# Will this change to a Trainium2 kernel pass its check?

The kernel runs 3 model parts in a row (olmo, olmoed, whisper) on the 8 cores of one Trainium2 chip. It is written with Tile and Bass and kept as a source tree under src/, which a build step joins into one file. The check builds it, runs it in the instruction-level simulator with the race detector on, and compares the outputs with a reference. The source before the change passes.

## The change

~~~diff
--- a/src/common/handover.py
+++ b/src/common/handover.py
@@ -1,14 +1,17 @@
 from src.common.isa import ALU, CORES
 def rows_to_all(k, rows, x):
     k.ex.swap(x[:], rows, "x", repeat="R (t b) c -> S (R t) (b c)", sizes={"b": 8})
-def sums_to_all(k, y, halves):
-    k.ex.swap(halves[:], y[:], "y", repeat="R p f -> S p R f")
-def add_halves(k, halves, x):
+def sums_to_all(k, y, halves, rows):
+    k.ex.swap(halves[0:rows], y[0:rows], "y", repeat="R p f -> S p R f")
+def sums_to_rank0(k, y, halves, rows):
+    k.nc.gpsimd.tensor_copy(halves[rows:, 0], y[rows:])
+    k.ex.to_rank0(halves[rows:], "y_rest")
+def add_halves(k, halves, x, ms, rows):
     die, w = CORES // 2, halves.shape[2]
-    add = lambda m: k.nc.vector.tensor_tensor(out=x[:, w * m : w * (m + 1)], in0=halves[:, m], in1=halves[:, die + m], op=ALU.add)
-    return [add(m) for m in range(die)][0]
-def store_slots(k, out, slots):
-    store(k, out.rearrange("(r t) (b c) -> (t b) r c", r=CORES, b=8), slots)
+    add = lambda m: k.nc.vector.tensor_tensor(out=x[rows, w * m : w * (m + 1)], in0=halves[rows, m], in1=halves[rows, die + m], op=ALU.add)
+    return [add(m) for m in ms]
+def store_slots(k, out, slots, queue=None):
+    store(k, out.rearrange("(r t) (b c) -> (t b) r c", r=CORES, b=8), slots, queue)
 def store(k, out, rows, queue=None):
     (queue or k.nc.scalar).dma_start(out=out, in_=rows)
 
--- a/src/common/products.py
+++ b/src/common/products.py
@@ -10,7 +10,8 @@
     for n, copy in enumerate(copies(k, letters)):
         ps, cols = bank(n), slice(width * n, width * (n + 1))
         product(ps[:], cols)
-        copy(out[:, cols], ps[:])
+        last = copy(out[:, cols], ps[:])
+    return last
 def transposes(k, ps, blocks, ident=None):
     for j, block in enumerate(blocks):
         k.nc.tensor.transpose(ps[:, j], block, k.c.ident[:] if ident is None else ident)
--- a/src/olmo/plan.py
+++ b/src/olmo/plan.py
@@ -25,8 +25,8 @@
         "y_own1": ([P, YW], F32),
         "ssq_all0": ([2 * CORES, P], F32),
         "ssq_all1": ([2 * CORES, P], F32),
+        "mix_all1": ([P, CORES, H, P],),
         "mix_all0": ([P, CORES, H, P],),
-        "mix_all1": ([P, CORES, H, P],),
     },
     sets=("ssq0", "ssq1", "mix0", "mix1"),
     reuse={
--- a/src/olmo/stages.py
+++ b/src/olmo/stages.py
@@ -127,8 +127,8 @@
     norm_and_add(k, 0, 2, k.tile("rows0", [P, CW])[:])
     rows_to_all(k, k.rows0[:], next_x)
     sent = k.ex.let_go(k.rows0[0:1, 0:1])
-    gate_up(k, 1, range(2, 6))
-    for t in range(6, 14):
+    gate_up(k, 1, range(2, 9))
+    for t in range(9, 14):
         k.fill.add(gate_up, k, 1, (t,))
     k.fill.add(second_hidden, k)
     down_units(k, 1, (6, 7), copies(k, "ADAD"))
--- a/src/olmoed/loads.py
+++ b/src/olmoed/loads.py
@@ -52,7 +52,8 @@
 def attention_loads(k):
     return [x for n in ("w_q", "w_k", "w_v") for x in head_loads(k, n)] + out_loads(k)
 def expert_loads(k):
-    return gate_up_loads(k, 0, ("w_gate",), (2, 3)) + gate_up_loads(k, 0, ("w_up",))
+    return gate_up_loads(k, 0, ("w_gate",), (2, 3)) + gate_up_loads(k, 1, ("w_up",), (0, 1, 2))
 def late_expert_loads(k):
-    return gate_up_loads(k, 0, ("w_gate",), (0, 1)) + gate_up_loads(k, 1, ("w_gate", "w_up"))
+    first = gate_up_loads(k, 0, ("w_up",)) + gate_up_loads(k, 0, ("w_gate",), (0, 1))
+    return first + gate_up_loads(k, 1, ("w_up",), (3,)) + gate_up_loads(k, 1, ("w_gate",))
 
--- a/src/olmoed/outproj.py
+++ b/src/olmoed/outproj.py
@@ -4,8 +4,9 @@
 def send_partial_rows(k):
     part = k.tile("part", [T, D], area="out", at=0)
     product = lambda ps, cols: contract(k, ps, lambda h: k.mixT[:, h], lambda h: k.w_o[h][:, cols], range(HL))
-    column_blocks(k, part, 512, "DADA", lambda n: k.turn([T, 512]), product)
+    last = column_blocks(k, part, 512, "DADA", lambda n: k.turn([T, 512]), product)
     k.ex.swap(k.parts, part[:], "parts", rearrange="R (S a) f -> S (R a) f")
+    return last
 def send_residual_rows(k):
     rows = k.tile("x2_rows", [TR * STEP, D], area="out", at=0)
     terms = [(t[:].rearrange("p a i -> p (a i)"), src) for t, src in ((k.own, k.x), (k.rowsel, k.parts))]
--- a/src/olmoed/plan.py
+++ b/src/olmoed/plan.py
@@ -24,12 +24,12 @@
     "cols": Span("rest", 38.75, 1),
 }
 TURN = (0, 1, 2, 3)
-TURN_LATER = (2, 3, 4, 0, 1)
+TURN_LATER = (4, 0, 1, 2, 3)
 BANK = {"warm": 5, "sums0": 6, "sums1": 7}
 def receive(k, before):
     k.st_every = before.ssq_all[0]
     k.parts, k.x2, k.x2_tile = flat(before.y_all1), flat(before.mix_all0), before.mix_all0
     k.hid_all = k.parts.rearrange("p (r f) -> p r f", r=TEAM)
 OVERFLOW = Phase("over_c", {"over_every": ([128, CORES, F],)}, sets=("over",))
-SUMS = Phase("hidden", {"halves": ([T, CORES, DT],)}, sets=("y",))
+SUMS = Phase("hidden", {"halves": ([T, CORES, DT],)}, sets=("y", "y_rest"))
 
--- a/src/olmoed/stages.py
+++ b/src/olmoed/stages.py
@@ -6,7 +6,7 @@
 from src.olmoed.config import DC, F, T
 from src.olmoed.constants import own_tokens, spread_expert_gain, spread_gates, spread_input_gain
 from src.olmoed.experts import exchange_hidden, gate_up_half, gather_tokens, hidden, token_rms
-from src.olmoed.loads import down_loads, expert_loads
+from src.olmoed.loads import down_loads, expert_loads, late_expert_loads
 from src.olmoed.plan import TURN_LATER
 from src.olmoed.outproj import send_partial_rows, send_residual_rows
 from src.olmoed.qkv import input_rms, project, transpose_x
@@ -32,16 +32,16 @@
     value_rows(k)
     k.fill.emit(2)
     raw_scores(k)
-    k.fill.emit(7)
-    k.banks.take_turns(TURN_LATER)
-    loads = expert_loads(k)
-    k.stream(loads)
+    k.stream(expert_loads(k))
+    k.fill.emit(3)
     norm_factors(k)
-    k.fill.emit(3)
     attend(k)
 def partial_rows(k):
-    send_partial_rows(k)
-    k.fill.emit(3)
+    sent = send_partial_rows(k)
+    k.fill.emit(1)
+    k.banks.take_turns(TURN_LATER)
+    k.stream(late_expert_loads(k), behind=sent)
+    k.fill.emit(4)
     spread_gates(k)
     spread_expert_gain(k)
     assign_slots(k)
--- a/src/schedule.py
+++ b/src/schedule.py
@@ -1,4 +1,4 @@
-from src.common.handover import add_halves, store, store_slots, sums_to_all
+from src.common.handover import add_halves, store, store_slots, sums_to_all, sums_to_rank0
 from src.common.isa import P
 from src.olmo import plan as olmo_plan
 from src.olmo import stages as olmo_stages
@@ -12,14 +12,12 @@
 from src.whisper import loads as whisper_loads
 from src.whisper import plan as whisper_plan
 from src.whisper import stages as whisper_stages
-from src.whisper.masks import masks_on_pool
-from src.whisper.vectors import vector_tiles
+from src.whisper.config import T as TEXT
 def run(olmo, olmoed, whisper):
-    for k in (olmoed, whisper):
-        k.tile("x", [P, D], area="x")
+    olmoed.tile("x", [P, D], area="x")
     run_olmo(olmo, olmoed)
     run_olmoed(olmo, olmoed, whisper)
-    run_whisper(whisper)
+    run_whisper(olmo, olmoed, whisper)
 def run_olmo(olmo, olmoed):
     with olmo.ex.phase(olmo_plan.PHASE, [*olmo_plan.PHASE.tiles(olmo), olmoed.x]):
         olmo_stages.start(olmo)
@@ -41,26 +39,29 @@
         olmoed_stages.partial_rows(olmoed)
         olmoed.stream(olmoed_loads.late_expert_loads(olmoed))
         olmoed_stages.finished_rows(olmoed)
-        store(olmo, olmo.out[0:P, :], olmoed.x[:])
         olmo_stages.last_rows(olmo)
         olmoed_stages.experts(olmoed)
 def run_olmoed(olmo, olmoed, whisper):
-    store_slots(olmo, olmo.out[P:, :], olmo.out_all)
     overflow(olmoed)
     with olmoed.ex.phase(olmoed_plan.SUMS, olmoed_plan.SUMS.tiles(olmoed)):
-        masks_on_pool(whisper)
-        vector_tiles(whisper)
+        whisper_stages.prepare(whisper)
         whisper.stream(whisper_loads.first_loads(whisper))
         down(olmoed)
-        sums_to_all(olmoed, olmoed.y, olmoed.halves)
-    arrived = add_halves(olmoed, olmoed.halves, whisper.x)
-    whisper.stream(whisper_loads.input_loads(whisper), behind=arrived)
-    store(olmoed, olmoed.out[:, :], whisper.x[:])
-def run_whisper(whisper):
+        sums_to_all(olmoed, olmoed.y, olmoed.halves, TEXT)
+        whisper_stages.start(whisper)
+        whisper.tile("x", [P, D], area="x")
+        *_, first = add_halves(olmoed, olmoed.halves, whisper.x, range(3), slice(0, TEXT))
+        whisper.stream(whisper_loads.input_loads(whisper), behind=first)
+        sums_to_rank0(olmoed, olmoed.y, olmoed.halves, TEXT)
+    add_halves(olmoed, olmoed.halves, whisper.x, (3,), slice(0, TEXT))
+    add_halves(olmoed, olmoed.halves, whisper.x, range(4), slice(TEXT, P))
+def run_whisper(olmo, olmoed, whisper):
     with whisper.ex.phase(whisper_plan.PHASE, whisper_stages.receive_buffers(whisper)):
-        whisper_stages.start(whisper)
         whisper_stages.self_attention_half(whisper)
         whisper_stages.cross_attention_half(whisper)
+        store(olmo, olmo.out[0:P, :], olmoed.x[:], whisper.nc.sync)
+        store_slots(olmo, olmo.out[P:, :], olmo.out_all, whisper.nc.sync)
+        store(olmoed, olmoed.out[:, :], whisper.x[:], whisper.nc.sync)
         whisper_stages.last_half(whisper)
     store(whisper, whisper.out[:, :], whisper.recf[:].rearrange("t r c -> t (r c)"), whisper.nc.sync)
 
--- a/src/whisper/layernorm.py
+++ b/src/whisper/layernorm.py
@@ -2,9 +2,7 @@
 from src.common.norms import inv_rms
 from src.common.products import keep_warm, transposes
 from src.whisper.config import COLS, D, EPS, KT, PAD, T
-from src.whisper.masks import build_perm
 from src.whisper.plan import PLAN
-from src.whisper.vectors import gain_bias_evac, gain_bias_rows
 EVAC = (("D", (0, 1, 2)), ("A", (3, 4)), ("D", (5, 6, 7)), ("A", (8, 9)))
 READY = (0, 3, 1, 4, 2, 5, 8, 6, 9, 7)
 def rstd_of(k, mv, tag):
@@ -39,11 +37,9 @@
         v.bn_stats(st[:, i, :], x[:, 320 * i:320 * (i + 1)])
     v.bn_aggr(mv[:], st[:])
     rstd = rstd_of(k, mv, "a")
-    build_perm(k)
     h = k.tile("h_a", [T, D], area="act")
     v.tensor_scalar(h[:], x, mv[:, 0:1], rstd[:], ALU.subtract, ALU.mult)
-    [gb] = gain_bias_evac(k, "a", gain_bias_rows(k, "a", "k0"))
-    return transpose_h(k, h, gb, k.perm[:], "a")
+    return transpose_h(k, h, k.gb_a, k.perm[:], "a")
 def residual_payload(k, ps, tag):
     pay = k.tile("pay_" + tag, [T, 86], F32, "act_m")
     pb = pay[:].bitcast(BF)[:, 0:COLS]
--- a/src/whisper/plan.py
+++ b/src/whisper/plan.py
@@ -6,8 +6,8 @@
     "early": Span("mid", 0, 64),
     "later": Span("low"),
     "act": Span("turn", 12),
-    "act_m": Span("turn", 0, 12),
-    "x": Span("rest", 0, 4),
+    "act_m": Span("turn", 0, 8),
+    "x": Span("turn", 8, 4),
     "const": Span("rest", 4, 4),
     "act_c": Span("rest", 8, 14),
     "recv": Span("rest", 22),
@@ -29,7 +29,7 @@
     sets=("mix", "x1", "maxima", "outputs", "mixA", "mixB", "x2", "down0", "down1", "rows"),
 )
 PLAN = {
-    "warm0": 6, "warm_a": 3, "qkvw": 4, "e3w": 14, "e4w": 17, "e5w": 2, "ln_m": 4,
+    "warm0": 26, "warm_a": 3, "qkvw": 4, "e3w": 14, "e4w": 17, "e5w": 2, "ln_m": 4,
     "e1": 14, "e2": 18, "ln_c": 3, "cq": 2, "per_pair": 2,
     "rescale_at": 5,
     "piece": 1280,
--- a/src/whisper/stages.py
+++ b/src/whisper/stages.py
@@ -6,31 +6,36 @@
 from src.whisper.cross_kv import CrossKV
 from src.whisper.layernorm import ln_gathered, ln_input
 from src.whisper.loads import down_loads, query_loads, value_loads
-from src.whisper.masks import copy_x_own, fills_on_pool, finish_masks
+from src.whisper.masks import build_perm, copy_x_own, fills_on_pool, finish_masks, masks_on_pool
 from src.whisper.mlp import mlp
 from src.whisper.plan import PHASE, PLAN
 from src.whisper.self_attn import project_qkv, self_attention, self_output
+from src.whisper.vectors import gain_bias_evac, gain_bias_rows, vector_tiles
 def receive_buffers(k):
     shared = PHASE.tiles(k)
     for t, n in ((k.recs_f, 3), (k.recmA, 1), (k.recmB, 2)):
         k.nc.gpsimd.memset(t[:, 8 * n * HALF:], 0.0)
     k.recs = k.recs_f[:, 0:24 * HALF].rearrange("p (r c) -> p r c", r=8)
     k.recd = (k.recd0[:], k.recd1[:])
-    k.nc.vector.memset(k.recf[:], 0.0)
+    k.nc.gpsimd.memset(k.recf[:, 1:], 0.0)
     return shared
+def prepare(k):
+    k.maps("gates")
+    masks_on_pool(k)
+    vector_tiles(k)
+    k.side = Side(k, "const")
+    build_perm(k)
+    finish_masks(k)
 def start(k):
     k.fill = Fill()
-    k.maps("gates")
-    k.nc.scalar.preload_act_table_set("natural_log_exp_and_others")
-    k.side = Side(k, "const")
+    keep_warm(k, PLAN["warm0"], "S1")
+    k.gb_a = gain_bias_evac(k, "a", gain_bias_rows(k, "a", "k0"))[0]
+def self_attention_half(k):
+    hT = ln_input(k)
     copy_x_own(k)
     fills_on_pool(k)
-    keep_warm(k, PLAN["warm0"], "S1")
     k.kv = CrossKV(k)
-def self_attention_half(k):
-    hT = ln_input(k)
     keep_warm(k, PLAN["warm_a"], "S1")
-    finish_masks(k)
     qkv = project_qkv(k, hT)
     keep_warm(k, PLAN["qkvw"], "S1", 256)
     self_attention(k, *qkv)
~~~

## Review

The diff reorders loads, banks and phases across three models. Where does src/olmoed/plan.py, named in the diff, place its areas, parts and the use of mix_all0?

~~~text
$ cat -n src/olmoed/plan.py | sed -n '1,40p'
1	from src.common.arena import Span
2	from src.common.exchange import Phase
3	from src.common.isa import CORES
4	from src.olmo.plan import flat
5	from src.olmoed.config import DT, F, T, TEAM
6	AREAS = {
7	    "gu0": Span("low"),
8	    "attn": Span("high"),
9	    "gu1": Span("mid", 0, 64, over=("attn",)),
10	    "const": Span("const", 5.75, 2.25),
11	    "early": Span("low", 0, 16, over=("gu0",)),
12	    "xT": Span("turn", 0, 4),
13	    "junk": Span("turn", 12, 4),
14	    "rows": Span("turn", 20, 4),
15	    "hidden": Span("turn", 0, 12, over=("xT",)),
16	    "over_a": Span("turn", 12, over=("junk", "rows")),
17	    "over_c": Span("turn", 0, 12, over=("xT", "hidden")),
18	    "tail": Span("turn", 12, over=("junk", "rows", "over_a")),
19	    "x": Span("rest", 0, 4),
20	    "slots": Span("rest", 22.5, 3.5),
21	    "out": Span("rest", 26, 4),
22	    "over_b": Span("rest", 26, 12.75, over=("out",)),
23	    "late": Span("rest", 26, 12.75, over=("out", "over_b")),
24	    "cols": Span("rest", 38.75, 1),
25	}
26	TURN = (0, 1, 2, 3)
27	TURN_LATER = (2, 3, 4, 0, 1)
28	BANK = {"warm": 5, "sums0": 6, "sums1": 7}
29	def receive(k, before):
30	    k.st_every = before.ssq_all[0]
31	    k.parts, k.x2, k.x2_tile = flat(before.y_all1), flat(before.mix_all0), before.mix_all0
32	    k.hid_all = k.parts.rearrange("p (r f) -> p r f", r=TEAM)
33	OVERFLOW = Phase("over_c", {"over_every": ([128, CORES, F],)}, sets=("over",))
34	SUMS = Phase("hidden", {"halves": ([T, CORES, DT],)}, sets=("y",))
~~~

src/olmoed/plan.py places parts in the earlier model's y_all1 and x2 in mix_all0, and gu1 over attn in mid 0 to 64. The diff swaps mix_all0 and mix_all1 in src/olmo/plan.py; in which area and order does that file place them?

~~~text
$ cat -n src/olmo/plan.py | sed -n '1,70p'
1	from src.common.arena import Span
2	from src.common.exchange import Phase
3	from src.common.isa import BF, CORES, F32, P
4	from src.olmo.config import CW, H, YW
5	AREAS = {
6	    "gate_up": Span("low"),
7	    "attn": Span("mid", 0, 12),
8	    "down": Span("mid", over=("attn",)),
9	    "x": Span("high", 0, 8),
10	    "xT": Span("high", 8, 8),
11	    "rope": Span("high", 16, 14),
12	    "rows": Span("high", 30, 2),
13	    "over": Span("turn"),
14	    "const": Span("const", 4.5, 1.25),
15	    "recv": Span("rest", 4, 18.5),
16	    "small": Span("rest", 30),
17	}
18	GU_BANKS = ((0, 1, 2, 3), (4, 5, 6, 7))
19	PHASE = Phase(
20	    "recv",
21	    {
22	        "y_all0": ([P, CORES, YW], F32),
23	        "y_all1": ([P, CORES, YW], F32),
24	        "y_own0": ([P, YW], F32),
25	        "y_own1": ([P, YW], F32),
26	        "ssq_all0": ([2 * CORES, P], F32),
27	        "ssq_all1": ([2 * CORES, P], F32),
28	        "mix_all0": ([P, CORES, H, P],),
29	        "mix_all1": ([P, CORES, H, P],),
30	    },
31	    sets=("ssq0", "ssq1", "mix0", "mix1"),
32	    reuse={
33	        "y0": "ssq0", "sums": "ssq0", "rows1": "ssq0", "y1": "ssq1", "part1": "ssq1",
34	        "part0": "mix0", "parts": "mix0", "hidden": "mix0", "x": "mix1", "x2": "mix1",
35	    },
36	)
37	def flat(t):
38	    t = t[:].rearrange("p r c -> p (r c)").bitcast(BF) if len(t.shape) == 3 else t[:].rearrange("p r h t -> p (r h t)")
39	    return t[:, 0 : CORES * CW]
40	def receive_again(k):
41	    k.part_all = [flat(k.mix_all0), flat(k.y_all0)]
42	    k.out_all = k.mix_all1[:].rearrange("p r h t -> p r (h t)")
43	DEPTH = 4
~~~

src/olmo/plan.py shows out_all is mix_all1, inside recv at rest 4 to 22.5, and the diff stores out_all only after cross_attention_half, while the whisper act_c area is rest 8 to 22. Which tiles use the const, act_c and act areas by name?

~~~text
$ grep -rnE '"act_c"|"act_m"|"act"|"const"|^(YW|CW|H|DH|HD|HL|T|DT|TR|STEP|TEAM|F|DC|D|KT|HALF|COLS|PAD)\b.* = |^[A-Z, ]+ = .*[0-9]|"small"' src
src/olmoed/down.py:4:HALF = DT // 2
src/olmoed/experts.py:46:    act, hid = k.tile("act", [128, F], F32, "late"), k.tile("hid", [128, F], area="late")
src/olmoed/config.py:2:T = 128
src/olmoed/config.py:3:D = 2048
src/olmoed/config.py:4:DC = D // CORES
src/olmoed/config.py:5:TR = T // CORES
src/olmoed/config.py:6:HL = 2
src/olmoed/config.py:7:HD = 128
src/olmoed/config.py:8:X = 32
src/olmoed/config.py:10:TEAM = 4
src/olmoed/config.py:12:DT = D // TEAM
src/olmoed/config.py:13:F = 512
src/olmoed/config.py:14:CAP = 32
src/olmoed/config.py:15:KT = D // 128
src/olmoed/config.py:16:EPS = 1e-05
src/olmoed/config.py:18:STEP = 7
src/olmoed/constants.py:8:    diagonal(g, k.tile("half_ident", [128, 128], area="const")[:], 0.5)
src/olmoed/constants.py:9:    triangle(g, k.tile("before", [128, 128], area="const")[:], 1.0, 0.0, lower=False, strict=True)
src/olmoed/constants.py:11:        k.tile("iota", [128, CAP], F32, "const")[:], pattern=[[1, CAP]], base=0, channel_multiplier=0,
src/olmoed/constants.py:14:    selector(g, k.tile("statsel", [2 * CORES, 2], F32, "const")[:], 2, fill=1.0 / D)
src/olmoed/constants.py:15:    g.tensor_copy(k.tile("all_k", [2 * CORES, T], F32, "const")[:], k.statsel[:, 1:2].to_broadcast([2 * CORES, T]))
src/olmoed/constants.py:16:    g.memset(k.tile("rowsel", [128, TR, STEP], area="const")[:], 0.0)
src/olmoed/constants.py:18:    g.memset(k.tile("own", [128, TR, STEP], area="const")[:], 0.0)
src/olmoed/constants.py:24:    k.nc.vector.tensor_copy(out=k.tile("ga", [128, KT], F32, "const")[:], in_=ps[:].rearrange("p h f -> p (h f)"))
src/olmoed/constants.py:28:    k.nc.vector.tensor_copy(out=k.tile("gm", [128, KT], F32, "const")[:], in_=ps[:].rearrange("p b f -> p (b f)"))
src/olmoed/plan.py:10:    "const": Span("const", 5.75, 2.25),
src/olmoed/plan.py:26:TURN = (0, 1, 2, 3)
src/olmoed/plan.py:28:BANK = {"warm": 5, "sums0": 6, "sums1": 7}
src/olmoed/plan.py:33:OVERFLOW = Phase("over_c", {"over_every": ([128, CORES, F],)}, sets=("over",))
src/olmoed/attention.py:8:TURNS = [T, 2 * HL, HALF]
src/whisper/cross_attn.py:27:    mloc = k.tile("mloc", [T, GH], F32, "act")
src/whisper/cross_attn.py:30:        S = {s: k.bank(f"S{s}", [128, 2, 512], name="sc_ps") for s in heads}
src/whisper/cross_attn.py:41:    k.tile("mb", [T, GH], area="const")
src/whisper/cross_attn.py:46:    theirs, top, a = k.tile("mb_r", [T, GH], area="const"), k.tile("top", [T, GH], F32, "const"), k.tile("a", [T, GH], F32, "const")
src/whisper/cross_attn.py:54:    A = k.tile("A", [128, GH, T], F32, "act_c")
src/whisper/cross_attn.py:59:    pT = k.tile("pT_c", [128, NKT, GH * T], area="act_c")
src/whisper/cross_attn.py:88:    oth, own = k.tile("oth", [128, GH, HALF], area="act"), k.tile("own", [128, GH, HALF], F32, "act")
src/whisper/cross_attn.py:92:    osum, rl = k.tile("osum", [128, GH, HALF], F32, "act"), k.tile("rl_c", [64, GH, HALF], F32, "act")
src/whisper/cross_attn.py:121:    nc.vector.tensor_tensor(k.tile("x2", [T, COLS], F32, "act_m")[:], yps[0:T, 0:COLS], k.x1r[:], ALU.add)
src/whisper/stages.py:25:    k.side = Side(k, "const")
(124 lines in all)
~~~

Where in src/common are Span and tile defined, since those decide which tiles wait on which earlier tiles at one place?

~~~text
$ grep -rnE 'def |class ' src/common
src/common/isa.py:14:def shards(columns="", rows="", vectors="", axes=ALL8):
src/common/isa.py:17:def bcast_mid(ap, n):
src/common/isa.py:19:def bcast_lead(ap, n):
src/common/products.py:2:def contract(k, out, lhsT, rhs, steps, first=True, last=True, **how):
src/common/products.py:6:def copies(k, letters):
src/common/products.py:9:def column_blocks(k, out, width, letters, bank, product):
src/common/products.py:14:def transposes(k, ps, blocks, ident=None):
src/common/products.py:17:def transposed(k, out, ps, blocks, copy, ident=None):
src/common/products.py:20:def identity_products(k, ps, blocks, first=True, last=True):
src/common/products.py:23:def row_on_all(k, ps, row, start=True, stop=True):
src/common/products.py:25:def spread_rows(k, ps, rows):
src/common/products.py:28:def keep_warm(k, n, bank, cols=512):
src/common/products.py:33:def keep_warm_in(k, n, ps):
src/common/handover.py:2:def rows_to_all(k, rows, x):
src/common/handover.py:4:def sums_to_all(k, y, halves):
src/common/handover.py:6:def add_halves(k, halves, x):
src/common/handover.py:10:def store_slots(k, out, slots):
src/common/handover.py:12:def store(k, out, rows, queue=None):
src/common/place.py:3:def own(k, n):
src/common/place.py:5:def of_member(k, n, team):
src/common/place.py:7:def of_team(k, n, team):
src/common/place.py:9:class Side:
src/common/place.py:10:    def __init__(self, k, area):
src/common/place.py:17:    def choose(self, out, first, second):
src/common/place.py:21:    def keep_on_first(self, out, src, factor):
src/common/place.py:23:    def clear_on_second(self, t, rows, tmp):
src/common/arena.py:8:class Span(NamedTuple):
src/common/arena.py:13:    def range(self):
src/common/arena.py:17:def check_areas(layer, spans):
src/common/arena.py:21:class Area:
src/common/arena.py:22:    def __init__(self, pool, name, span):
src/common/arena.py:26:    def tile(self, name, shape, dtype=BF, at=None):
src/common/arena.py:39:class Arena:
src/common/arena.py:40:    def __init__(self, tc, stack):
src/common/arena.py:43:    def areas(self, layer, spans):
src/common/arena.py:46:    def bank(self, i, shape, dtype=F32, name="ps"):
src/common/arena.py:48:class Banks:
src/common/arena.py:49:    def __init__(self, arena, names, turn):
src/common/arena.py:51:    def tile(self, at, shape, dtype=F32, name="ps"):
src/common/arena.py:53:    def next(self, shape, dtype=F32):
(116 lines in all)
~~~

A and pT_c are both in act_c (src/whisper/cross_attn.py:54-59), and placement is in src/common/arena.py. How does Area.tile pick offsets?

~~~text
$ cat -n src/common/arena.py | sed -n '1,60p'
1	from itertools import combinations, cycle
2	from typing import NamedTuple
3	from concourse import mybir
4	from src.common.isa import BF, F32, PSUM
5	KIB = 1024
6	ZONES = {"low": (0, 64), "mid": (64, 32), "high": (96, 32), "turn": (128, 32), "const": (160, 8), "rest": (168, 39.75)}
7	BANK_BYTES = 2048
8	class Span(NamedTuple):
9	    zone: str
10	    lo: float = 0
11	    size: float | None = None
12	    over: tuple = ()
13	    def range(self):
14	        start, whole = ZONES[self.zone]
15	        first = int((start + self.lo) * KIB)
16	        return first, first + int((whole - self.lo if self.size is None else self.size) * KIB)
17	def check_areas(layer, spans):
18	    for m, n in combinations(spans, 2):
19	        (a, b), (c, d) = spans[m].range(), spans[n].range()
20	        assert b <= c or d <= a or m in spans[n].over or n in spans[m].over, f"{layer}: areas {m} and {n} share bytes"
21	class Area:
22	    def __init__(self, pool, name, span):
23	        self.pool, self.name, self.places = pool, name, {}
24	        self.lo, self.hi = span.range()
25	        self.next = self.lo
26	    def tile(self, name, shape, dtype=BF, at=None):
27	        size = mybir.dt.size(dtype)
28	        for n in shape[1:]:
29	            size *= n
30	        size = -(-size // 32) * 32
31	        if at is not None:
32	            offset = self.lo + int(at * KIB)
33	        else:
34	            offset, room = self.places.setdefault(name, (self.next, size))
35	            assert size <= room, f"{name}: the first tile of this name was smaller"
36	            self.next = max(self.next, offset + room)
37	        assert self.lo <= offset and offset + size <= self.hi, f"{name}: area {self.name} is {offset + size - self.hi} bytes too small"
38	        return self.pool.tile(shape, dtype, name=name, tag=f"{name}_{offset}", offset=offset)
39	class Arena:
40	    def __init__(self, tc, stack):
41	        self.sbuf = stack.enter_context(tc.tile_pool(name="arena", bufs=1))
42	        self.psum = stack.enter_context(tc.tile_pool(name="banks", bufs=1, space=PSUM))
43	    def areas(self, layer, spans):
44	        check_areas(layer, spans)
45	        return {name: Area(self.sbuf, f"{layer}.{name}", span) for name, span in spans.items()}
46	    def bank(self, i, shape, dtype=F32, name="ps"):
47	        return self.psum.tile(shape, dtype, name=f"{name}_b{i}", tag=f"{name}_b{i}", offset=BANK_BYTES * i)
48	class Banks:
49	    def __init__(self, arena, names, turn):
50	        self.arena, self.names, self.turn = arena, names, cycle(turn)
51	    def tile(self, at, shape, dtype=F32, name="ps"):
52	        return self.arena.bank(self.names.get(at, at), shape, dtype, name)
53	    def next(self, shape, dtype=F32):
54	        return self.arena.bank(next(self.turn), shape, dtype)
55	    def take_turns(self, turn):
56	        self.turn = cycle(turn)
~~~

Area.tile packs the tiles given no at= in order of first use, at fixed offsets in one pool, so act_c grows up from rest 8. What are the values of YW, CW, H, GH, NKT and T, which whisper tiles are in act_c, and where are out_all, x2_tile and mix_all1 used?

~~~text
$ grep -rnE '^(YW|CW|H|GH|NKT|T|CORES|D|KT|COLS|HALF|PT)\b = |act_c|"x"|out_all|x2_tile|mix_all1' src
src/olmoed/down.py:4:HALF = DT // 2
src/olmoed/experts.py:20:            p.signal("emptied", out, [k.hT[n], banks[n], *([k.x2_tile, k.take, k.gm] if n == 3 else ())])
src/olmoed/config.py:2:T = 128
src/olmoed/config.py:3:D = 2048
src/olmoed/config.py:15:KT = D // 128
src/olmoed/plan.py:19:    "x": Span("rest", 0, 4),
src/olmoed/plan.py:31:    k.parts, k.x2, k.x2_tile = flat(before.y_all1), flat(before.mix_all0), before.mix_all0
src/whisper/cross_attn.py:54:    A = k.tile("A", [128, GH, T], F32, "act_c")
src/whisper/cross_attn.py:59:    pT = k.tile("pT_c", [128, NKT, GH * T], area="act_c")
src/whisper/config.py:2:T = 96
src/whisper/config.py:3:D = 1280
src/whisper/config.py:4:KT = 10
src/whisper/config.py:6:NKT = 6
src/whisper/config.py:7:COLS = 160
src/whisper/config.py:8:GH = 5
src/whisper/config.py:10:HALF = 48
src/whisper/mlp.py:21:    hid = k.tile("hid", [128, 5 * T + PAD], area="act_c")
src/whisper/mlp.py:34:        part = k.tile(f"part{h}", [T, 8, COLS // 2], area="act_c")
src/whisper/plan.py:10:    "x": Span("rest", 0, 4),
src/whisper/plan.py:12:    "act_c": Span("rest", 8, 14),
src/schedule.py:19:        k.tile("x", [P, D], area="x")
src/schedule.py:48:    store_slots(olmo, olmo.out[P:, :], olmo.out_all)
src/common/isa.py:10:CORES = 8
src/common/handover.py:3:    k.ex.swap(x[:], rows, "x", repeat="R (t b) c -> S (R t) (b c)", sizes={"b": 8})
src/common/rope.py:4:HALF = 64
src/olmo/stages.py:19:    k.mix_all, k.ssq_all = (k.mix_all0, k.mix_all1), (k.ssq_all0, k.ssq_all1)
src/olmo/stages.py:145:    norm_and_add(k, 1, 5, k.out_all[:, 0, :])
src/olmo/stages.py:146:    k.ex.to_rank0(k.out_all, "rows1")
src/olmo/config.py:2:T = 256
src/olmo/config.py:4:D = 2048
src/olmo/config.py:5:KT = D // P
src/olmo/config.py:6:CW = D // CORES
src/olmo/config.py:7:H = 2
src/olmo/config.py:15:YW = YC + 2
src/olmo/plan.py:9:    "x": Span("high", 0, 8),
src/olmo/plan.py:29:        "mix_all1": ([P, CORES, H, P],),
src/olmo/plan.py:34:        "part0": "mix0", "parts": "mix0", "hidden": "mix0", "x": "mix1", "x2": "mix1",
src/olmo/plan.py:42:    k.out_all = k.mix_all1[:].rearrange("p r h t -> p r (h t)")
src/olmo/loads.py:13:    k.x = [k.tile(f"x{i}", [P, D], area="x") for i in range(NT)]
src/olmo/loads.py:14:    x_loads = [Load((t, k.ins["x"][i * P : (i + 1) * P, :])) for i, t in enumerate(k.x)]
(41 lines in all)
~~~

A has 5*96*4=1920 bytes, pT_c 6*480*2=5760, so if these two are placed first in act_c, in either order, they end 15872 bytes into rest; the olmoed x still sits at rest 0 to 4. Hazard one: out_all may now overlap one of them. What is YC in src/olmo/config.py, which sets its start?

~~~text
$ cat -n src/olmo/config.py | sed -n '1,24p'
1	from src.common.isa import CORES, P, shards
2	T = 256
3	NT = T // P
4	D = 2048
5	KT = D // P
6	CW = D // CORES
7	H = 2
8	E = 128
9	F = 1024
10	FT = F // P
11	TOK = P // CORES
12	EPS = 1e-06
13	SM_SCALE = 0.088388348
14	YC = CW // 2
15	YW = YC + 2
16	def tokens(i):
17	    return slice(i * P, (i + 1) * P)
18	def input_shard_spec():
19	    return shards("w_q w_k w_v w_o w_gate w_up", "w_down", "g_qn g_kn g_a2")
~~~

The packing order alone does not say when pT_c is taken. Does cross_attention_half call the code that allocates A and pT_c, before the moved store of out_all?

~~~text
$ cat -n src/whisper/stages.py | sed -n '14,85p'
14	    shared = PHASE.tiles(k)
15	    for t, n in ((k.recs_f, 3), (k.recmA, 1), (k.recmB, 2)):
16	        k.nc.gpsimd.memset(t[:, 8 * n * HALF:], 0.0)
17	    k.recs = k.recs_f[:, 0:24 * HALF].rearrange("p (r c) -> p r c", r=8)
18	    k.recd = (k.recd0[:], k.recd1[:])
19	    k.nc.vector.memset(k.recf[:], 0.0)
20	    return shared
21	def start(k):
22	    k.fill = Fill()
23	    k.maps("gates")
24	    k.nc.scalar.preload_act_table_set("natural_log_exp_and_others")
25	    k.side = Side(k, "const")
26	    copy_x_own(k)
27	    fills_on_pool(k)
28	    keep_warm(k, PLAN["warm0"], "S1")
29	    k.kv = CrossKV(k)
30	def self_attention_half(k):
31	    hT = ln_input(k)
32	    keep_warm(k, PLAN["warm_a"], "S1")
33	    finish_masks(k)
34	    qkv = project_qkv(k, hT)
35	    keep_warm(k, PLAN["qkvw"], "S1", 256)
36	    self_attention(k, *qkv)
37	    k.stream(query_loads(k), behind=k.gates["mix"])
38	    k.fill.emit(PLAN["e1"])
39	    self_output(k)
40	    k.fill.emit(PLAN["e2"])
41	def cross_attention_half(k):
42	    hT = ln_gathered(k, k.rec1, k.gb_c, k.perm[:], "c")
43	    k.stream(value_loads(k), behind=k.gates["ln_c"])
44	    cross_queries(k, hT)
45	    diag = cross_maxima(k)
46	    k.stream(down_loads(k), behind=k.gates["maxima"])
47	    cross_attention(k, diag)
48	    cross_output(k)
49	def last_half(k):
50	    mlp(k, ln_gathered(k, k.rec2, k.gb_m, k.c.ident[0:T, 0:T], "m"))
~~~

YC is 128 and YW 130, so recv tiles before mix_all1 now take 8320+1088+1024 bytes if packed the same way; mix_all1 starts at 14528 of rest, below 15872. cross_attention is called before the moved store. How does src/schedule.py interleave olmo's stages with olmoed's loads?

~~~text
$ cat -n src/schedule.py | sed -n '23,68p'
23	def run_olmo(olmo, olmoed):
24	    with olmo.ex.phase(olmo_plan.PHASE, [*olmo_plan.PHASE.tiles(olmo), olmoed.x]):
25	        olmo_stages.start(olmo)
26	        olmo_stages.queries_and_keys(olmo)
27	        olmo_stages.attention(olmo)
28	        olmo_stages.output_projection(olmo)
29	        olmoed_constants(olmoed)
30	        olmoed.stream([olmoed_loads.small_load(olmoed)])
31	        olmo_stages.hidden(olmo)
32	        loads = olmoed_loads.attention_loads(olmoed)
33	        sent = olmo_stages.first_sums(olmo)
34	        olmoed.stream(loads[:3], behind=sent)
35	        sent = olmo_stages.first_rows(olmo, olmoed.x)
36	        olmoed.stream(loads[3:], behind=sent)
37	        olmoed.fill = olmo.fill
38	        olmoed_plan.receive(olmoed, olmo)
39	        olmoed_stages.prepare(olmoed)
40	        olmoed_stages.attention(olmoed)
41	        olmoed_stages.partial_rows(olmoed)
42	        olmoed.stream(olmoed_loads.late_expert_loads(olmoed))
43	        olmoed_stages.finished_rows(olmoed)
44	        store(olmo, olmo.out[0:P, :], olmoed.x[:])
45	        olmo_stages.last_rows(olmo)
46	        olmoed_stages.experts(olmoed)
47	def run_olmoed(olmo, olmoed, whisper):
48	    store_slots(olmo, olmo.out[P:, :], olmo.out_all)
49	    overflow(olmoed)
50	    with olmoed.ex.phase(olmoed_plan.SUMS, olmoed_plan.SUMS.tiles(olmoed)):
51	        masks_on_pool(whisper)
52	        vector_tiles(whisper)
53	        whisper.stream(whisper_loads.first_loads(whisper))
54	        down(olmoed)
55	        sums_to_all(olmoed, olmoed.y, olmoed.halves)
56	    arrived = add_halves(olmoed, olmoed.halves, whisper.x)
57	    whisper.stream(whisper_loads.input_loads(whisper), behind=arrived)
58	    store(olmoed, olmoed.out[:, :], whisper.x[:])
59	def run_whisper(whisper):
60	    with whisper.ex.phase(whisper_plan.PHASE, whisper_stages.receive_buffers(whisper)):
61	        whisper_stages.start(whisper)
62	        whisper_stages.self_attention_half(whisper)
63	        whisper_stages.cross_attention_half(whisper)
64	        whisper_stages.last_half(whisper)
65	    store(whisper, whisper.out[:, :], whisper.recf[:].rearrange("t r c -> t (r c)"), whisper.nc.sync)
~~~

run_olmo line 42 streams late_expert_loads and is an unchanged context line, while partial_rows now streams them too, so they are streamed twice. Hazard two: expert loads over olmo weights still to be read. What does olmo queue in fill for gate_up and down?

~~~text
$ cat -n src/olmo/stages.py | sed -n '88,150p'
88	    for h in range(H):
89	        maxima(k, 1, h)
90	        exps(k, 1, h)
91	    for h in range(H):
92	        probabilities(k, 1, h)
93	    probs_T(k, 1)
94	    send_mix(k, 1)
95	    k.stream(k.down_loads, depth=DEPTH)
96	    late_constants(k)
97	def hidden(k):
98	    y_norm(k, 0)
99	    y_part(k, 0)
100	    gate_up_open(k, 0)
101	    gate_up(k, 0, range(0, 9))
102	    o_project(k, 1)
103	    load_own_rows(k)
104	    gate_up(k, 0, range(9, 11))
105	    x_part(k, 1)
106	    gate_up(k, 0, range(11, 14))
107	    k.nc.scalar.preload_act_table_set("silu_and_others")
108	    finish_hidden(k, 0, range(14, KT))
109	    k.nc.scalar.preload_act_table_set("natural_log_exp_and_others")
110	    for i in range(NT):
111	        k.ex.send(k.y_own[i][:], k.ys[i][:], "part0", rearrange="R (S t) c -> S (t R) c")
112	def first_sums(k):
113	    k.tile("late", [P, 4, CW], F32, area="over", at=24)
114	    k.part = [[k.tile(f"part{i}_{n}", [P, 512], area="over", at=12 + 4 * i + n) for n in range(4)] for i in range(NT)]
115	    down_by_arrival(k, 0, (0, 1, 2, 3), copies(k, "ADAD"))
116	    k.ex.arrive("part0")
117	    return k.ex.let_go(*(t[0:1, 0:1] for t in k.part[0]))
118	def first_rows(k, next_x):
119	    y_norm(k, 1)
120	    y_part(k, 1)
121	    gate_up_open(k, 1)
122	    gate_up(k, 1, range(0, 1))
123	    square_rows(k, fold_partials(k, 0, 1), 0)
124	    own_sums(k, 0, 0)
125	    own_rows(k, 0)
126	    gate_up(k, 1, (1,))
127	    norm_and_add(k, 0, 2, k.tile("rows0", [P, CW])[:])
128	    rows_to_all(k, k.rows0[:], next_x)
129	    sent = k.ex.let_go(k.rows0[0:1, 0:1])
130	    gate_up(k, 1, range(2, 6))
131	    for t in range(6, 14):
132	        k.fill.add(gate_up, k, 1, (t,))
133	    k.fill.add(second_hidden, k)
134	    down_units(k, 1, (6, 7), copies(k, "ADAD"))
135	    return sent
136	def second_hidden(k):
137	    k.nc.scalar.preload_act_table_set("silu_and_others")
138	    finish_hidden(k, 1, range(14, KT))
139	    k.nc.scalar.preload_act_table_set("natural_log_exp_and_others")
140	def last_rows(k):
141	    k.ex.arrive("part1")
142	    own_sums(k, 1, 5)
143	    own_rows(k, 1)
144	    square_rows(k, fold_partials(k, 1, 5), 1)
145	    norm_and_add(k, 1, 5, k.out_all[:, 0, :])
146	    k.ex.to_rank0(k.out_all, "rows1")
~~~

olmo fill now holds gate_up for 9 to 13, second_hidden, and likely units from down_units; late_expert_loads is streamed in partial_rows before emit(4). Which bytes of gu0 and gu1 does each expert load take, and how many units are emitted?

~~~text
$ grep -rnE 'fill\.(add|emit)|def (down_units|down_unit|gate_up_loads|head_loads|stream|down_loads|out_loads)|w_down|"gu[01]|gu\{|area="(down|attn)"|, "(down|attn)"|k\.down\b|"gate_up"' src
src/olmoed/stages.py:33:    k.fill.emit(2)
src/olmoed/stages.py:35:    k.fill.emit(7)
src/olmoed/stages.py:40:    k.fill.emit(3)
src/olmoed/stages.py:44:    k.fill.emit(3)
src/olmoed/config.py:23:        "w_down": ("core_a", None, ("core_b", "hbm")),
src/olmoed/overflow.py:33:            k.stream.now(w, by_partition(k.ins["w_down"][XC * r + e]), k.nc.scalar)
src/olmoed/plan.py:7:    "gu0": Span("low"),
src/olmoed/plan.py:9:    "gu1": Span("mid", 0, 64, over=("attn",)),
src/olmoed/plan.py:11:    "early": Span("low", 0, 16, over=("gu0",)),
src/olmoed/loads.py:24:def gate_up_loads(k, c, names, experts=range(XC)):
src/olmoed/loads.py:30:            loads += block_loads(k, tiles, src, f"gu{c}", 8 * e + 32 * (n == "w_up"), 4)
src/olmoed/loads.py:33:def down_loads(k):
src/olmoed/loads.py:36:        src = by_partition(k.ins["w_down"][x])
src/olmoed/loads.py:39:            t = k.tile(f"wd{x}_{i}", [128, n, DT], area="gu0", at=4 * x + i)
src/olmoed/loads.py:44:def head_loads(k, name):
src/olmoed/loads.py:46:    loads = block_loads(k, tiles, k.ins[name].rearrange("(h p i) n -> h p i n", h=2, i=8), "attn")
src/olmoed/loads.py:49:def out_loads(k):
src/olmoed/loads.py:50:    k.w_o = [k.tile(f"w_o{h}", [128, D], area="attn") for h in range(HL)]
src/whisper/cross_attn.py:20:    k.fill.emit(PLAN["cq"])
src/whisper/cross_attn.py:38:        k.fill.emit(PLAN["per_pair"])
src/whisper/cross_attn.py:76:        k.fill.emit(1)
src/whisper/stages.py:38:    k.fill.emit(PLAN["e1"])
src/whisper/stages.py:40:    k.fill.emit(PLAN["e2"])
src/whisper/cross_kv.py:15:            self.fill.add(unit[what[0]], int(what[1]), int(what[2:] or 0))
src/whisper/cross_kv.py:18:            self.fill.emit(1)
src/whisper/cross_kv.py:22:            self.fill.emit(1)
src/whisper/config.py:16:        **shards("w_o w_co w_up", "w_down", "b_o b_co b_up b_down"),
src/whisper/mlp.py:32:    weights = [w[:].rearrange("p (s h c) -> p s h c", s=8, h=2) for w in k.w_down]
src/whisper/layernorm.py:25:        k.fill.emit(PLAN["ln_c"])
src/whisper/loads.py:38:def down_loads(k):
src/whisper/loads.py:39:    k.w_down = [k.tile(f"w_down{j}", [128, D], area="later") for j in range(5)]
src/whisper/loads.py:40:    return [Load(*((t, k.ins["w_down"][128 * j:128 * j + 128, :]) for j, t in enumerate(k.w_down)))]
src/olmo/stages.py:28:    k.tile("qT", [P, H, T], area="attn")
src/olmo/stages.py:29:    k.tile("kT", [P, H, T], area="attn")
src/olmo/stages.py:132:        k.fill.add(gate_up, k, 1, (t,))
src/olmo/stages.py:133:    k.fill.add(second_hidden, k)
src/olmo/config.py:19:    return shards("w_q w_k w_v w_o w_gate w_up", "w_down", "g_qn g_kn g_a2")
src/olmo/plan.py:6:    "gate_up": Span("low"),
src/olmo/attention.py:12:    qh = k.tile(f"qh{i}", [P, CW], area="attn")
src/olmo/attention.py:16:    kh = k.tile(f"kh{i}", [P, CW], area="attn")
(51 lines in all)
~~~

src/olmoed/loads.py:30 puts gu1 w_up at 32 and up (high, clear of mid) and w_gate at 0 to 32, the whole of mid where olmo down lies. What does the library in lib/concourse do when an older tile is read after a newer one took its bytes?

~~~text
$ grep -rnE '[Dd]eadlock|[Uu]se.after|[Ss]tale|already released|after (it was )?release|was released|overwritten|evict' lib/concourse
(library or docs, not printed)
~~~

The library lines did not show the rule for a tile read after its bytes were given away. Still unread are down_units, Phase.tiles and stream. Does the changed build meet a cycle of slot waits?

## Verdict

1. The change delays the stores of olmo.out_all until after cross_attention_half, puts mix_all1 before mix_all0, and streams late_expert_loads inside partial_rows.
2. Before, src/schedule.py:48 stored out_all before any whisper stage. If phase tiles pack in listed order, mix_all1 now begins in rest at 4096+8320+1088+1024=14528. In act_c (from 8192), A takes 1920 bytes and pT_c 5760, together ending at 15872 if they are placed first. The store reads mix_all1 after cross_attention has likely allocated A over it, so A waits for a reader emitted after its own users. This weighs most.
3. src/olmoed/loads.py:30 places gu1 w_up from 32 KiB in high, clear of mid, and w_gate at 0 to 32, all of mid, where olmo down lies. Before, src/schedule.py:42 streamed it after partial_rows. Now it comes before emit(4). If down_units adds units reading down, these tiles wait on later readers too. down_units was not read: open.
4. Line 42 remains, so the late loads are streamed twice; the effect is open.
5. x at rest 0 to 4 is kept: whisper x moves to turn 8 to 12, beside halves at turn 0 to 8.
6. TURN_LATER banks, y_rest counts and the sync queue were not traced: open.
7. The slot wait rule was not read. Waits on later readers likely give a cycle.

Forecast: deadlock.

## The check

~~~text
tile_stack_olmo_olmoed_whisper.py: 49 modules, 2275 lines
E   concourse.bass_interp.DeadlockException: Deadlock detected!
E   Tile w_gate0_2_1957 (needed by I-5132, InstRemoteWaitInc from src/common/stream.py:25) is waiting for a slot of tag 'w_gate0_2_65536' of pool 'arena' (bufs=1); live tiles on the bytes of that tag's free slots: wd0_320.
E   Tile gates_all_2062 (needed by I-2063, InstTensorCopy from src/olmoed/constants.py:33) is waiting for a slot of tag 'gates_all_12672' of pool 'arena' (bufs=1); live tiles on the bytes of that tag's free slots: w_gate1_1_1954.
E   If tiles on the same bytes must be live at the same time, give one of them other bytes, for example with offset= or a larger ring window.
Core 0 deadlocked waiting for tile slot w_gate0_2_1957 (space=SB, bytes=524288, tag=Some("w_gate0_2_65536_arena_95")) in I-5132
Core 0 deadlocked waiting for tile slot gates_all_2062 (space=SB, bytes=16384, tag=Some("gates_all_12672_arena_95")) in I-2063
(cores stuck: [0]; every core's waits and its program are in check.log)
1 failed
~~~

## Finding the cause

The build answered the question with a slot deadlock: w_gate0_2 at 65536 waits on olmo's wd0, and gates_all waits on w_gate1_1. Where does partial_rows now stream the late loads relative to the fill units and spread_gates in the changed src/olmoed/stages.py?

~~~text
$ cat -n src/olmoed/stages.py | sed -n '1,75p'
1	from src.common.isa import F32
2	from src.common.products import keep_warm
3	from src.olmoed.attention import (
4	    attend, norm_factors, raw_scores, rotation_tables, row_sum, send_row_sums, turn_heads, value_rows,
5	)
6	from src.olmoed.config import DC, F, T
7	from src.olmoed.constants import own_tokens, spread_expert_gain, spread_gates, spread_input_gain
8	from src.olmoed.experts import exchange_hidden, gate_up_half, gather_tokens, hidden, token_rms
9	from src.olmoed.loads import down_loads, expert_loads, late_expert_loads
10	from src.olmoed.plan import TURN_LATER
11	from src.olmoed.outproj import send_partial_rows, send_residual_rows
12	from src.olmoed.qkv import input_rms, project, transpose_x
13	from src.olmoed.routing import assign_slots, count_tokens, slot_scales, slots_on_partitions
14	WAIT_UP = 8
15	def prepare(k):
16	    own_tokens(k)
17	    spread_input_gain(k)
18	    rotation_tables(k)
19	    k.tile("st", [T, 2], F32, "early")
20	    k.maps("qk")
21	def attention(k):
22	    transpose_x(k)
23	    input_rms(k)
24	    k.ps_qk, k.ps_v = [k.turn([T, DC]) for _ in range(2)], k.turn([T, DC])
25	    for i, w in enumerate((k.w_q, k.w_k)):
26	        project(k, k.ps_qk[i][:], w)
27	        row_sum(k, i)
28	    send_row_sums(k)
29	    for i in range(2):
30	        turn_heads(k, i)
31	    project(k, k.ps_v[:], k.w_v)
32	    value_rows(k)
33	    k.fill.emit(2)
34	    raw_scores(k)
35	    k.stream(expert_loads(k))
36	    k.fill.emit(3)
37	    norm_factors(k)
38	    attend(k)
39	def partial_rows(k):
40	    sent = send_partial_rows(k)
41	    k.fill.emit(1)
42	    k.banks.take_turns(TURN_LATER)
43	    k.stream(late_expert_loads(k), behind=sent)
44	    k.fill.emit(4)
45	    spread_gates(k)
46	    spread_expert_gain(k)
47	    assign_slots(k)
48	    slots_on_partitions(k)
49	    count_tokens(k)
50	    k.fill.drain()
51	def finished_rows(k):
52	    send_residual_rows(k)
53	def experts(k):
54	    keep_warm(k, 10, "warm")
55	    gather_tokens(k)
56	    token_rms(k)
57	    k.ps_g, k.ps_u = k.turn([128, F]), k.turn([128, F])
58	    k.ps_last = [k.turn([128, F // 2]) for _ in range(2)]
59	    gate_up_half(k, 0)
60	    k.stream(down_loads(k))
61	    slot_scales(k)
62	    gate_up_half(k, 1, wait=WAIT_UP)
63	    hidden(k)
64	    exchange_hidden(k)
65	    keep_warm(k, 46, "warm")
~~~

The message names tiles of the expert loads at low and mid bytes. Which tiles does gate_up_loads create, at which offsets, and how does late_expert_loads order them in src/olmoed/loads.py?

~~~text
$ cat -n src/olmoed/loads.py | sed -n '1,62p'
1	from src.common.rope import angle_load
2	from src.common.stream import Load, as_row, by_partition
3	from src.olmoed.config import D, DC, DT, F, HL, KT, X, XC, XT
4	def small_load(k):
5	    ins = k.ins
6	    k.maps("w", "wd")
7	    k.tile("g_a_rows", [16, 2, 8, 8], area="rows")
8	    k.tile("gate_rows", [16, 8, X], area="rows")
9	    k.tile("g_m_rows", [16, 4, 8, 4], area="rows")
10	    k.tile("gqk_row", [1, 2, DC], area="rows")
11	    return Load(
12	        (k.g_a_rows, ins["g_a"].rearrange("(h a j f) -> a h j f", h=2, a=16, j=8)),
13	        *angle_load(k, "rows", 1).parts,
14	        (k.gate_rows, ins["gates"].rearrange("(a j) f -> a j f", a=16)),
15	        *((k.gqk_row, k.gqk_row[:, i], as_row(ins[g])) for i, g in enumerate(("g_qn", "g_kn"))),
16	        (k.g_m_rows, ins["g_m"].rearrange("(b a j f) -> a b j f", b=4, a=16, j=8)),
17	    )
18	def block_loads(k, tiles, src, area, at=None, step=0):
19	    out = []
20	    for n, name in enumerate(tiles):
21	        shape = list(src.shape)[1:]
22	        out.append(Load((k.tile(name, shape, area=area, at=None if at is None else at + step * n), src[n])))
23	    return out
24	def gate_up_loads(k, c, names, experts=range(XC)):
25	    loads = []
26	    for n in names:
27	        for e in experts:
28	            src = k.ins[n][e].rearrange("(b p j) f -> b p j f", b=4, j=4)[2 * c : 2 * c + 2]
29	            tiles = [f"{n}{e}_{2 * c + h}" for h in range(2)]
30	            loads += block_loads(k, tiles, src, f"gu{c}", 8 * e + 32 * (n == "w_up"), 4)
31	            k.w |= {(n, e, 2 * c + h): getattr(k, t) for h, t in enumerate(tiles)}
32	    return loads
33	def down_loads(k):
34	    loads = []
35	    for x in range(XT):
36	        src = by_partition(k.ins["w_down"][x])
37	        n = 4 if x < XT - 1 else 2
38	        for i in range(0, 4, n):
39	            t = k.tile(f"wd{x}_{i}", [128, n, DT], area="gu0", at=4 * x + i)
40	            loads.append(Load((t, src[:, i : i + n])))
41	            for j in range(n):
42	                k.wd[x, i + j] = t[:, j]
43	    return loads
44	def head_loads(k, name):
45	    tiles = [f"{name}_{h}" for h in range(2)]
46	    loads = block_loads(k, tiles, k.ins[name].rearrange("(h p i) n -> h p i n", h=2, i=8), "attn")
47	    setattr(k, name, [getattr(k, t)[:, i] for t in tiles for i in range(8)])
48	    return loads
49	def out_loads(k):
50	    k.w_o = [k.tile(f"w_o{h}", [128, D], area="attn") for h in range(HL)]
51	    return [Load((t, k.ins["w_o"][128 * h : 128 * h + 128, :])) for h, t in enumerate(k.w_o)]
52	def attention_loads(k):
53	    return [x for n in ("w_q", "w_k", "w_v") for x in head_loads(k, n)] + out_loads(k)
54	def expert_loads(k):
55	    return gate_up_loads(k, 0, ("w_gate",), (2, 3)) + gate_up_loads(k, 1, ("w_up",), (0, 1, 2))
56	def late_expert_loads(k):
57	    first = gate_up_loads(k, 0, ("w_up",)) + gate_up_loads(k, 0, ("w_gate",), (0, 1))
58	    return first + gate_up_loads(k, 1, ("w_up",), (3,)) + gate_up_loads(k, 1, ("w_gate",))
~~~

gates_all is requested by src/olmoed/constants.py:33 according to the message. In which area does that file place its gate tiles?

~~~text
$ cat -n src/olmoed/constants.py | sed -n '18,50p'
18	    g.memset(k.tile("own", [128, TR, STEP], area="const")[:], 0.0)
19	def own_tokens(k):
20	    k.nc.scalar.copy(out=k.own[:, :, 0:1], in_=k.c.ident[:, own(k, TR)].unsqueeze(2))
21	def spread_input_gain(k):
22	    ps = k.turn([128, 2, 8])
23	    spread_rows(k, ps[:], k.g_a_rows[:].rearrange("a h j f -> a j h f"))
24	    k.nc.vector.tensor_copy(out=k.tile("ga", [128, KT], F32, "const")[:], in_=ps[:].rearrange("p h f -> p (h f)"))
25	def spread_expert_gain(k):
26	    ps = k.turn([128, 4, 4])
27	    spread_rows(k, ps[:], k.g_m_rows[:].rearrange("a b j f -> a j b f"))
28	    k.nc.vector.tensor_copy(out=k.tile("gm", [128, KT], F32, "const")[:], in_=ps[:].rearrange("p b f -> p (b f)"))
29	def spread_gates(k):
30	    ps = k.turn([T, X])
31	    spread_rows(k, ps[:], k.gate_rows[:])
32	    every = k.tile("gates_all", [T, X], F32, "early")
33	    k.nc.vector.tensor_copy(out=every[:], in_=ps[:])
34	    k.tile("gates", [T, XT + XC], F32, "slots")
35	    for out, at in ((k.gates[:, 0:XT], of_team(k, XT, TEAM)), (k.gates[:, XT:], own(k, XC))):
36	        k.nc.scalar.copy(out=out, in_=every[:, at])
~~~

The olmo tile wd0 is the live one in mid. The fill units that read it come from down_units; what do those units read in src/olmo/ffn.py, and how many are added?

~~~text
$ cat -n src/olmo/ffn.py | sed -n '1,75p'
1	from src.common.isa import AF, ALU, F32, P
2	from src.common.order import Pipeline
3	from src.common.products import contract
4	from src.olmo.config import FT, KT
5	from src.olmo.plan import GU_BANKS
6	def gate_up_open(k, i):
7	    k.gu[i] = [k.bank(b, [P, 2, 2, P], F32, f"gu{i}") for b in GU_BANKS[i]]
8	    k.gu_fresh |= {(i, b) for b in range(FT // 2)}
9	def gate_up(k, i, ts):
10	    for t in ts:
11	        for m in range(FT):
12	            for j in range(2):
13	                gate_up_step(k, i, j, t, m)
14	def gate_up_step(k, i, j, t, m):
15	    b, h = divmod(m, 2)
16	    fresh = (i, b) in k.gu_fresh
17	    k.gu_fresh.discard((i, b))
18	    weight, out = k.wgu[j, t // 2][:, t % 2, m * P : (m + 1) * P], k.gu[i][b][:, j, h]
19	    return k.nc.tensor.matmul(out, weight, k.x2T[i][:, t], start=fresh, stop=t == KT - 1, skip_group_check=True)
20	def finish_hidden(k, i, ts):
21	    nc = k.nc
22	    k.hT[i] = [k.tile(f"hT{i}_{b}", [P, 2, P], area="over", at=8 + 2 * i + b / 2) for b in range(FT // 2)]
23	    sg = [k.tile(f"sg{j}", [P, 2, P], F32) for j in range(2)]
24	    weights = list({id(w): w for w in (k.wgu_tile[j, t // 2] for t in ts for j in range(2))}.values())
25	    with Pipeline(k, f"gu{i}", "summed", "gated", "ready") as p:
26	        for b, ps in enumerate(k.gu[i]):
27	            last = b == FT // 2 - 1
28	            for h in range(2):
29	                for t in ts:
30	                    for j in range(2):
31	                        mm = gate_up_step(k, i, j, t, 2 * b + h)
32	            p.signal("summed", mm, [*weights, k.x2T[i]] if last else ())
33	            p.wait(nc.scalar, "summed")
34	            if b >= 2:
35	                p.wait(nc.scalar, "ready", b - 1)
36	            p.signal("gated", nc.scalar.activation(sg[b % 2][:], ps[:, 0], AF.Silu))
37	            p.wait(nc.vector, "gated")
38	            out = nc.vector.tensor_tensor(out=k.hT[i][b][:], in0=ps[:, 1], in1=sg[b % 2][:], op=ALU.mult)
39	            p.signal("ready", out, [k.hT[i][b], ps, *(sg if last else ())])
40	        p.wait(nc.gpsimd, "summed", 1)
41	def down_sum(k, ps, i, n, ms):
42	    hidden = lambda m: k.hT[i][m // 2][:, m % 2]
43	    weight = lambda m: k.wd[m // 2][:, m % 2, 512 * n : 512 * (n + 1)]
44	    contract(k, ps[:], hidden, weight, ms, ms[0] == 0, ms[-1] == FT - 1)
45	def down_copy(k, ps, i, n, copy):
46	    copy(k.part[i][n][:], ps[:])
47	    k.ex.send(k.part_all[i][:, 512 * n : 512 * (n + 1)], k.part[i][n][:], f"part{i}", rearrange="R (S t) f -> S (R t) f")
48	def down_by_arrival(k, i, banks, copies):
49	    ps = [k.bank(b, [P, 512], F32, "dn") for b in banks]
50	    for q in range(FT // 2):
51	        for n in range(4):
52	            down_sum(k, ps[n], i, n, range(2 * q, 2 * q + 2))
53	    for n in range(4):
54	        down_copy(k, ps[n], i, n, copies[n])
55	def down_units(k, i, banks, copies):
56	    def half(n, h):
57	        k.fill.flush()
58	        if h == 0:
59	            k.dn = k.bank(banks[n % 2], [P, 512], F32, "dn")
60	        down_sum(k, k.dn, i, n, range(4 * h, 4 * h + 4))
61	        if h == 1:
62	            k.fill.later(down_copy, k, k.dn, i, n, copies[n])
63	    for n in range(4):
64	        for h in range(2):
65	            k.fill.add(half, n, h)
~~~

Beyond these two waits, the moved store of out_all could meet a third one. Does check.log hold tile waits of the deadlock on mix_all1, pT_c, wd0 and gates_all?

~~~text
$ grep -rnE '^.{0,200}(waiting for a slot|mix_all1.*(pT_c|live)|pT_c.*live)' check.log
18746:E   Tile w_gate0_2_1957 (needed by I-5132, InstRemoteWaitInc from src/common/stream.py:25) is waiting for a slot of tag 'w_gate0_2_65536' of pool 'arena' (bufs=1); live tiles on the bytes of that tag's free slots: wd0_320.
18747:E   Tile gates_all_2062 (needed by I-2063, InstTensorCopy from src/olmoed/constants.py:33) is waiting for a slot of tag 'gates_all_12672' of pool 'arena' (bufs=1); live tiles on the bytes of that tag's free slots: w_gate1_1_1954.
~~~

src/olmo/ffn.py:63-65 adds 8 down units that read wd; the fill of 14 has emitted 2+3+1=6 when late_expert_loads requests mid, so all 8 are pending. gates_all is in early over low. How does src/common/stream.py order loads and treat behind?

~~~text
$ cat -n src/common/stream.py | sed -n '1,70p'
1	from src.common.isa import P
2	from src.common.order import follow
3	LANES = 8
4	class Load:
5	    def __init__(self, *parts, piece=None, queue=None):
6	        self.parts = [(p[0], p[0][:], p[1]) if len(p) == 2 else p for p in parts]
7	        self.how = {"max_dma_last_dim": piece} if piece else {}
8	        self.queue = queue
9	    def tiles(self):
10	        return list({id(t): t for t, _, _ in self.parts}.values())
11	def as_row(vector):
12	    return vector[:].unsqueeze(0)
13	def by_partition(weight):
14	    return weight[:, :].rearrange("(p k) n -> p k n", p=P)
15	def weight_load(k, name, area, piece=None):
16	    src = by_partition(k.ins[name])
17	    return Load((k.tile(name, list(src.shape), area=area), src), piece=piece)
18	class Stream:
19	    def __init__(self, tc):
20	        self.tc, self.nc, self.count = tc, tc.nc, 0
21	        self.lanes = [tc.alloc_semaphore(f"lane{n}") for n in range(LANES)]
22	    def __call__(self, loads, *, behind=None, depth=LANES, name="loads"):
23	        done, issued = {}, {}
24	        gate = behind if isinstance(behind, tuple) else None
25	        with self.tc.tile_critical(name=name, done=done) as section:
26	            for n, load in enumerate(loads):
27	                queue = load.queue or self.nc.sync
28	                if gate is not None and n == 0:
29	                    queue.wait_ge(*gate)
30	                if self.count >= depth:
31	                    before = self.lanes[(self.count - depth) % LANES]
32	                    queue.wait_ge(before, issued.get(before.num, 0))
33	                lane = self.lanes[self.count % LANES]
34	                for _, out, src in load.parts:
35	                    queue.dma_start(out=out, in_=src, **load.how).then_inc(lane, 16)
36	                issued[lane.num] = issued.get(lane.num, 0) + 16 * len(load.parts)
37	                done[lane, issued[lane.num]] = load.tiles()
38	                self.count += 1
39	        if behind is not gate:
40	            follow(self.tc, section, behind, "loads behind an exchange")
41	    def now(self, out, in_, queue):
42	        return queue.dma_start(out=out, in_=in_)
~~~

It also matters where early tiles are last used. Which early tiles exist in src/olmoed, and where do st and the 'early' area appear?

~~~text
$ grep -rnE '"early"|late_expert_loads|st_every|k\.st\b' src/olmoed
src/olmoed/stages.py:9:from src.olmoed.loads import down_loads, expert_loads, late_expert_loads
src/olmoed/stages.py:19:    k.tile("st", [T, 2], F32, "early")
src/olmoed/stages.py:43:    k.stream(late_expert_loads(k), behind=sent)
src/olmoed/routing.py:6:    mask = k.tile("mask", [T, n], area="early")
src/olmoed/routing.py:13:    take = k.tile("take_all", [T, n, CAP], area="early")
src/olmoed/routing.py:24:    mask = k.tile("count_mask", [16, 8 * X], area="early")
src/olmoed/routing.py:30:    count = k.tile("count", [1, X], F32, "early")
src/olmoed/constants.py:32:    every = k.tile("gates_all", [T, X], F32, "early")
src/olmoed/plan.py:11:    "early": Span("low", 0, 16, over=("gu0",)),
src/olmoed/plan.py:30:    k.st_every = before.ssq_all[0]
src/olmoed/attention.py:11:    spread_angles(k, k.turn([T, 1, 2, HALF]), "early")
src/olmoed/attention.py:12:    k.table = [[k.tile(f"g{m}{i}", TURNS, F32, "early") for m in "cs"] for i in range(2)]
src/olmoed/attention.py:17:    sum_squares(k, k.st[:, i : i + 1], k.ps_qk[i][:], k.tile(f"st_junk{i}", [T, DC], F32, "early")[:], k.rstd[:])
src/olmoed/attention.py:19:    ps, mine = k.turn([2, T]), k.tile("st_mine", [2, T], F32, "early")
src/olmoed/attention.py:20:    return send_sums(k, ps[:], mine[:], k.st[:], k.st_every[:], "sums")
src/olmoed/attention.py:23:    k.qk[i] = k.tile(f"qk{i}", TURNS, area="early")
src/olmoed/attention.py:26:    k.tile("v", [T, HL, HD], area="early")
src/olmoed/attention.py:29:    qkT, heads = k.tile("qkT", [HD, 2 * HL, T], area="early"), [k.qk[i][:, 2 * h : 2 * h + 2] for i in range(2) for h in range(HL)]
src/olmoed/attention.py:37:    k.nc.tensor.matmul(ps[:, 0:T], lhsT=k.all_k[:], rhs=k.st_every[:], start=True, stop=True)
src/olmoed/attention.py:38:    k.nc.tensor.matmul(ps[:, T : T + 1], lhsT=k.st_every[:], rhs=k.statsel[:, 0:1], start=True, stop=True)
src/olmoed/attention.py:39:    inv_rms(k, k.tile("rn", [T, T + 1], F32, "early")[:], ps[:], EPS)
src/olmoed/attention.py:42:    s, p = k.tile("s", [T, HL, T], F32, "early"), k.tile("p", [T, HL, T], area="early")
src/olmoed/attention.py:43:    top, total = (k.tile(n, [T, HL], F32, "early") for n in ("top", "total"))
src/olmoed/attention.py:54:    pT = k.tile("pT", [T, HL, T], area="early")
src/olmoed/attention.py:59:    k.nc.scalar.copy(out=k.tile("mixT", [HD, HL, T], area="early")[:], in_=ps[:])
src/olmoed/loads.py:56:def late_expert_loads(k):
~~~

The packing of recv tiles was only assumed so far. How does Phase.tiles in src/common/exchange.py place its tiles?

~~~text
$ grep -rnE 'class|def |tile\(|acquire|release|kept|let_go' src/common/exchange.py
8:class Phase(NamedTuple):
13:    def tiles(self, k):
14:        return [k.tile(name, shape, *(dtype or (BF,)), area=self.area) for name, (shape, *dtype) in self.buffers.items()]
15:class Exchange:
16:    def __init__(self, tc):
19:    def phase(self, phase, shared):
25:    def _sem(self, name):
33:    def _await(self, name, inc, dsts):
35:        self.cc.wait_inc(sem, inc, acquire=dsts)
38:    def send(self, dst, src, name, **pattern):
43:    def arrive(self, name):
46:    def swap(self, dst, src, name, **pattern):
49:    def let_go(self, *places):
51:    def gate(self, name):
54:    def _arms(self):
57:    def to_rank0(self, slots, name):
65:                self.cc.wait_inc(sem, total, acquire=[slots[:, 1:, :]])
66:    def to_pair(self, moves, name, acquire):
76:        self._await(name, PORTS, acquire)
77:    def to_team(self, every, src, name, team):
~~~

src/common/stream.py puts each list of loads in one tile_critical section, and early tiles share low with gu0. The placement of recv in exchange.py is sequential tile by tile. Does splitting the section remove both named slot waits?

The message names w_gate0_2 (gu1, mid) waiting on olmo's wd0, and gates_all (early, low) waiting on w_gate1_1 (gu0). The change put k.stream(late_expert_loads(k), behind=sent) at src/olmoed/stages.py:43. The fill holds 5 gate_up units, second_hidden and 8 down units; 2+3+1=6 are emitted by then, so the 8 down units that read wd (src/olmo/ffn.py:43) come after mid is requested. spread_gates at line 45 also comes after, and its gates_all lies in early, an area on the bytes of gu0 w_gate of experts 0 and 1. Before, the loads were streamed at src/schedule.py:42, after fill.drain and the routing; that line still stands, so they were also streamed twice. The up weights alone (low from 32 KiB, high from 24) can go early.

~~~diff
--- a/src/olmoed/loads.py
+++ b/src/olmoed/loads.py
@@ -53,7 +53,8 @@
     return [x for n in ("w_q", "w_k", "w_v") for x in head_loads(k, n)] + out_loads(k)
 def expert_loads(k):
     return gate_up_loads(k, 0, ("w_gate",), (2, 3)) + gate_up_loads(k, 1, ("w_up",), (0, 1, 2))
+def up_loads(k):
+    return gate_up_loads(k, 0, ("w_up",)) + gate_up_loads(k, 1, ("w_up",), (3,))
 def late_expert_loads(k):
-    first = gate_up_loads(k, 0, ("w_up",)) + gate_up_loads(k, 0, ("w_gate",), (0, 1))
-    return first + gate_up_loads(k, 1, ("w_up",), (3,)) + gate_up_loads(k, 1, ("w_gate",))
+    return gate_up_loads(k, 0, ("w_gate",), (0, 1)) + gate_up_loads(k, 1, ("w_gate",))
 
--- a/src/olmoed/stages.py
+++ b/src/olmoed/stages.py
@@ -6,7 +6,7 @@
 from src.olmoed.config import DC, F, T
 from src.olmoed.constants import own_tokens, spread_expert_gain, spread_gates, spread_input_gain
 from src.olmoed.experts import exchange_hidden, gate_up_half, gather_tokens, hidden, token_rms
-from src.olmoed.loads import down_loads, expert_loads, late_expert_loads
+from src.olmoed.loads import down_loads, expert_loads, up_loads
 from src.olmoed.plan import TURN_LATER
 from src.olmoed.outproj import send_partial_rows, send_residual_rows
 from src.olmoed.qkv import input_rms, project, transpose_x
@@ -40,7 +40,7 @@
     sent = send_partial_rows(k)
     k.fill.emit(1)
     k.banks.take_turns(TURN_LATER)
-    k.stream(late_expert_loads(k), behind=sent)
+    k.stream(up_loads(k), behind=sent)
     k.fill.emit(4)
     spread_gates(k)
     spread_expert_gain(k)
~~~

Both named slot waits should vanish, since mid and low 0 to 16 KiB are requested after the drain and the routing. A second slot deadlock is likely: A over mix_all1, whose store comes after cross_attention_half.

~~~text
tile_stack_olmo_olmoed_whisper.py: 49 modules, 2276 lines
E   concourse.bass_interp.WorkerFailure: Worker process crashed during simulation: 2 (exit code 1), 4 (exit code 1), 5 (exit code 1), 6 (exit code 1), 7 (exit code 1), 8 (exit code 1)
E   Worker 2 raised RuntimeError: Attempt to read data for sbuf tensor halves_3149 (id: 293) accessed memory that's potentially conflicting with
E     - x2T1_573 (debug: Some(OpDebugInfo(OpDebugInfoData { op_name: None, tensorizer_id: None, filename: Some("tile_stack_olmo_olmoed_whisper.py"), lineno: Some(62), bass_funcname: Some("common_arena__Area.tile"), kernel_name: Some("test_tile_stack_olmo_olmoed_whisper:timed_kernel"), 
E    [len(self.mem_ids) = 403]
E   caused by RuntimeError: in instruction I-3553: OpDebugInfo(OpDebugInfoData { op_name: None, tensorizer_id: None, filename: Some("tile_stack_olmo_olmoed_whisper.py"), lineno: Some(366), bass_funcname: Some("common_handover__add_halves.<locals>.<lambda>"), kernel_name: Some("test_tile_stack_olmo_olmoed_whisper:timed_kernel"), 
E   (The other workers' errors are in this exception's `raised`, and on stderr.)
1 failed
~~~

The build is accepted, so both slot waits are gone and the expected slot deadlock over A did not appear. The run stops in add_halves, in a read of halves over x2T1 bytes. Which cores and slots does to_rank0 write and await in src/common/exchange.py?

~~~text
$ cat -n src/common/exchange.py | sed -n '8,80p'
8	class Phase(NamedTuple):
9	    area: str
10	    buffers: dict
11	    sets: tuple
12	    reuse: dict = {}
13	    def tiles(self, k):
14	        return [k.tile(name, shape, *(dtype or (BF,)), area=self.area) for name, (shape, *dtype) in self.buffers.items()]
15	class Exchange:
16	    def __init__(self, tc):
17	        self.tc, self.cc, self.phases = tc, None, 0
18	    @contextmanager
19	    def phase(self, phase, shared):
20	        self.phases += 1
21	        with self.tc.collective(replica_groups=CHIP, shared_outs=[t[:] for t in shared], sems=len(phase.sets)) as self.cc:
22	            self.sems, self.reuse = dict(zip(phase.sets, self.cc.sems)), phase.reuse
23	            self.sent, self.opened, self.arrived, self.counts = {}, {}, {}, {}
24	            yield
25	    def _sem(self, name):
26	        own = self.reuse.get(name, name)
27	        if name not in self.opened:
28	            before = [n for n in self.opened if self.reuse.get(n, n) == own]
29	            between = lambda n: self.opened[n] > self.arrived[before[-1]] and n in self.arrived
30	            assert not before or any(between(n) for n in self.sent if n not in before), f"{name}: semaphore of {before[-1]} in use"
31	            self.opened[name] = len(self.opened) + len(self.arrived)
32	        return self.sems[own]
33	    def _await(self, name, inc, dsts):
34	        sem = self._sem(name)
35	        self.cc.wait_inc(sem, inc, acquire=dsts)
36	        self.arrived[name] = len(self.opened) + len(self.arrived)
37	        self.counts[name] = inc + max((n for other, n in self.counts.items() if self._sem(other) is sem), default=0)
38	    def send(self, dst, src, name, **pattern):
39	        assert name not in self.arrived, f"{name} has arrived"
40	        sem, (incs, dsts) = self._sem(name), self.sent.setdefault(name, ([], []))
41	        incs.append(self.cc.remote_dma_broadcast_einops(dst, src, remote_sem=sem, **pattern))
42	        dsts.append(dst)
43	    def arrive(self, name):
44	        incs, dsts = self.sent[name]
45	        self._await(name, sum(incs), dsts)
46	    def swap(self, dst, src, name, **pattern):
47	        self.send(dst, src, name, **pattern)
48	        self.arrive(name)
49	    def let_go(self, *places):
50	        return [self.tc.nc.gpsimd.tensor_copy(place, place) for place in places][-1]
51	    def gate(self, name):
52	        assert self.phases == 1, "only the first phase starts at 0"
53	        return self._sem(name).sem, self.counts[name]
54	    def _arms(self):
55	        for arm in self.tc.SwitchCoreId(engines=[ENG.Pool], n=ARMS):
56	            yield Core(arm)
57	    def to_rank0(self, slots, name):
58	        sem = self._sem(name)
59	        for core in self._arms():
60	            if core.rank:
61	                to, slot = core.peer(0), slots[:, core.rank, :]
62	                self.cc.remote_dma(slot, slots[:, 0, :], remote_sem=sem, pid=to.pid, routing_id=to.rid, dma_engine_mask=to.mask)
63	            else:
64	                total = sum(core.mask(r, 0).bit_count() for r in range(1, CORES))
65	                self.cc.wait_inc(sem, total, acquire=[slots[:, 1:, :]])
66	    def to_pair(self, moves, name, acquire):
67	        sem, share = self._sem(name), PORTS // len(moves)
68	        for core in self._arms():
69	            assert core.peer(core.rank ^ 1).mask == ALL_ENGINES
70	            dsts = [core.dst(core.rank ^ 1, dst, sem) for dst, _ in moves]
71	            masks = [((1 << share) - 1) << (share * i) for i in range(len(moves))]
72	            self.cc.remote_dma_fused([
73	                bass.RemoteDMATransfer(dma_engine_mask=mask, srcs=[bass.Src(src)], dsts=[dst])
74	                for mask, dst, (_, src) in zip(masks, dsts, moves)
75	            ])
76	        self._await(name, PORTS, acquire)
77	    def to_team(self, every, src, name, team):
78	        sem, busy = self._sem(name), 4
79	        for core in self._arms():
80	            me, pieces = core.rank % team, [[] for _ in range(PORTS)]
~~~

The message does not say which rows or slots of halves the failing read covers. Does check.log give the partition and byte ranges of the read of halves_3149?

~~~text
$ grep -rnE '^.{0,400}(Attempt to read data for sbuf tensor halves|in instruction I-35[0-9]+|partitions?[ :=]+\[?[0-9])' check.log
17:RuntimeError: in instruction I-3553: OpDebugInfo(OpDebugInfoData { op_name: None, tensorizer_id: None, filename: Some("tile_stack_olmo_olmoed_whisper.py"), lineno: Some(366), bass_funcname: Some("common_handover__add_halves.<locals>.<lambda>"), kernel_name: Some("test_tile_stack_ol
33:RuntimeError: Attempt to read data for sbuf tensor halves_3149 (id: 293) accessed memory that's potentially conflicting with
37:RuntimeError: in instruction I-3553: OpDebugInfo(OpDebugInfoData { op_name: None, tensorizer_id: None, filename: Some("tile_stack_olmo_olmoed_whisper.py"), lineno: Some(366), bass_funcname: Some("common_handover__add_halves.<locals>.<lambda>"), kernel_name: Some("test_tile_stack_ol
53:RuntimeError: Attempt to read data for sbuf tensor halves_3149 (id: 293) accessed memory that's potentially conflicting with
57:RuntimeError: in instruction I-3553: OpDebugInfo(OpDebugInfoData { op_name: None, tensorizer_id: None, filename: Some("tile_stack_olmo_olmoed_whisper.py"), lineno: Some(366), bass_funcname: Some("common_handover__add_halves.<locals>.<lambda>"), kernel_name: Some("test_tile_stack_ol
73:RuntimeError: Attempt to read data for sbuf tensor halves_3149 (id: 293) accessed memory that's potentially conflicting with
77:RuntimeError: in instruction I-3553: OpDebugInfo(OpDebugInfoData { op_name: None, tensorizer_id: None, filename: Some("tile_stack_olmo_olmoed_whisper.py"), lineno: Some(366), bass_funcname: Some("common_handover__add_halves.<locals>.<lambda>"), kernel_name: Some("test_tile_stack_ol
93:RuntimeError: Attempt to read data for sbuf tensor halves_3149 (id: 293) accessed memory that's potentially conflicting with
97:RuntimeError: in instruction I-3553: OpDebugInfo(OpDebugInfoData { op_name: None, tensorizer_id: None, filename: Some("tile_stack_olmo_olmoed_whisper.py"), lineno: Some(366), bass_funcname: Some("common_handover__add_halves.<locals>.<lambda>"), kernel_name: Some("test_tile_stack_ol
113:RuntimeError: Attempt to read data for sbuf tensor halves_3149 (id: 293) accessed memory that's potentially conflicting with
117:RuntimeError: in instruction I-3553: OpDebugInfo(OpDebugInfoData { op_name: None, tensorizer_id: None, filename: Some("tile_stack_olmo_olmoed_whisper.py"), lineno: Some(366), bass_funcname: Some("common_handover__add_halves.<locals>.<lambda>"), kernel_name: Some("test_tile_stack_o
133:RuntimeError: Attempt to read data for sbuf tensor halves_3149 (id: 293) accessed memory that's potentially conflicting with
150:E   Worker 2 raised RuntimeError: Attempt to read data for sbuf tensor halves_3149 (id: 293) accessed memory that's potentially conflicting with
[cut]
~~~

src/common/exchange.py:59-65 showed that cores other than 0 send slot 0 to core 0, and core 0 alone awaits slots 1 onward. The log grep gave no row ranges. Does clearing those rows before the phase opens cure the failing read of halves?

The message names a read of halves in add_halves on workers 2, 4, 5, 6, 7 and 8 over bytes last written through x2T1; worker 1 (core 0) is not listed. The change sends rows 0 to 95 to all cores (sums_to_all with TEXT=96) and rows 96 to 127 by to_rank0. In src/common/exchange.py:59-65 each other core sends slot 0 to core 0, and core 0 alone awaits slots 1 to 7. A core other than 0 has written slot 0 of rows 96 to 127 by tensor_copy, yet the change's last add_halves reads slots 0 to 7 of these rows on each core. Slots 1 to 7 there still hold old bytes. A clear must precede remote writes to core 0, so it belongs before the phase opens, as receive_buffers does for recf.

~~~diff
--- a/src/schedule.py
+++ b/src/schedule.py
@@ -43,7 +43,9 @@
         olmoed_stages.experts(olmoed)
 def run_olmoed(olmo, olmoed, whisper):
     overflow(olmoed)
-    with olmoed.ex.phase(olmoed_plan.SUMS, olmoed_plan.SUMS.tiles(olmoed)):
+    sums = olmoed_plan.SUMS.tiles(olmoed)
+    olmoed.nc.vector.memset(olmoed.halves[TEXT:, 1:], 0.0)
+    with olmoed.ex.phase(olmoed_plan.SUMS, sums):
         whisper_stages.prepare(whisper)
         whisper.stream(whisper_loads.first_loads(whisper))
         down(olmoed)
~~~

The read of halves should find bytes written through halves on each core, and core 0 receives after the clear. The check likely passes; a failure at the late store of mix_all1 against A remains possible.

~~~text
tile_stack_olmo_olmoed_whisper.py: 49 modules, 2278 lines
Relative error of output 0 in the simulator: 4.606e-03
Relative error of output 1 in the simulator: 5.827e-03
Relative error of output 2 in the simulator: 6.940e-03
1 passed
~~~

The fix was run again with one part left out at a time (lines of the changed kernel):
- src/olmoed/loads.py:56: needed; without it: 
- src/olmoed/loads.py:57: not needed, the check passes without it.
- src/olmoed/stages.py:9: needed; without it: E   NameError: name 'up_loads' is not defined
- src/olmoed/stages.py:43: needed; without it: E   NameError: name 'late_expert_loads' is not defined
- src/schedule.py:46: needed; without it: E   concourse.bass_interp.WorkerFailure: Worker process crashed during simulation: 3 (exit code 1), 4 (exit code 1), 5 (exit code 1), 6 (exit code 1), 7 (exit code 1)

What is left of the fix, which passes:

~~~diff
--- a/src/olmoed/loads.py
+++ b/src/olmoed/loads.py
@@ -53,6 +53,8 @@
     return [x for n in ("w_q", "w_k", "w_v") for x in head_loads(k, n)] + out_loads(k)
 def expert_loads(k):
     return gate_up_loads(k, 0, ("w_gate",), (2, 3)) + gate_up_loads(k, 1, ("w_up",), (0, 1, 2))
+def up_loads(k):
+    return gate_up_loads(k, 0, ("w_up",)) + gate_up_loads(k, 1, ("w_up",), (3,))
 def late_expert_loads(k):
     first = gate_up_loads(k, 0, ("w_up",)) + gate_up_loads(k, 0, ("w_gate",), (0, 1))
     return first + gate_up_loads(k, 1, ("w_up",), (3,)) + gate_up_loads(k, 1, ("w_gate",))
--- a/src/olmoed/stages.py
+++ b/src/olmoed/stages.py
@@ -6,7 +6,7 @@
 from src.olmoed.config import DC, F, T
 from src.olmoed.constants import own_tokens, spread_expert_gain, spread_gates, spread_input_gain
 from src.olmoed.experts import exchange_hidden, gate_up_half, gather_tokens, hidden, token_rms
-from src.olmoed.loads import down_loads, expert_loads, late_expert_loads
+from src.olmoed.loads import down_loads, expert_loads, up_loads
 from src.olmoed.plan import TURN_LATER
 from src.olmoed.outproj import send_partial_rows, send_residual_rows
 from src.olmoed.qkv import input_rms, project, transpose_x
@@ -40,7 +40,7 @@
     sent = send_partial_rows(k)
     k.fill.emit(1)
     k.banks.take_turns(TURN_LATER)
-    k.stream(late_expert_loads(k), behind=sent)
+    k.stream(up_loads(k), behind=sent)
     k.fill.emit(4)
     spread_gates(k)
     spread_expert_gain(k)
--- a/src/schedule.py
+++ b/src/schedule.py
@@ -43,7 +43,9 @@
         olmoed_stages.experts(olmoed)
 def run_olmoed(olmo, olmoed, whisper):
     overflow(olmoed)
-    with olmoed.ex.phase(olmoed_plan.SUMS, olmoed_plan.SUMS.tiles(olmoed)):
+    sums = olmoed_plan.SUMS.tiles(olmoed)
+    olmoed.nc.vector.memset(olmoed.halves[TEXT:, 1:], 0.0)
+    with olmoed.ex.phase(olmoed_plan.SUMS, sums):
         whisper_stages.prepare(whisper)
         whisper.stream(whisper_loads.first_loads(whisper))
         down(olmoed)
~~~

## Why

The change streamed late_expert_loads in partial_rows, before the eight down units reading wd and before spread_gates. The build deadlocked: w_gate0_2 waited on wd0, gates_all on w_gate1_1. With up_loads there instead it was accepted; the runs do not separate the two waits. The run then failed reading halves: add_halves reads slots 1 to 7 of rows 96 to 127 on each core, but to_rank0 fills them on core 0 alone. A memset before the phase made it pass; without it the run failed again.

The verdict gave most weight to A over mix_all1, yet that late store, on the sync queue, stands in the passing version.

Streaming w_gate of gu0 experts 0 and 1 and of gu1 before the down units and spread_gates deadlocked the build; streaming them first in run_olmo, after partial_rows and its fill.drain, held.

Read before the verdict: src/olmoed/plan.py:1-40, src/olmo/plan.py:1-70, src/common/arena.py:1-60, src/olmo/config.py:1-24, src/whisper/stages.py:14-85, src/schedule.py:23-68, src/olmo/stages.py:88-150.
